# Will this change to a Trainium2 kernel pass its check?

The kernel runs 3 model parts in a row (amd135, samvit, qwen05) on the 8 cores of one Trainium2 chip. It is written with Tile and Bass and kept as a source tree under src/, which a build step joins into one file. The check builds it, runs it in the instruction-level simulator with the race detector on, and compares the outputs with a reference. The source before the change passes.

## The change

~~~diff
--- a/src/amd135/mlp.py
+++ b/src/amd135/mlp.py
@@ -47,7 +47,7 @@
 def act(k, r):
     t, s, a = k.t, k.s, k.act
     a.wait_ge(s.rs, 2 * r + 2)
-    a.wait_ge(s.hk, 8 * r)
+    a.wait_ge(s.hk, 8)
     for j in range(UNITS + 1):
         if j < UNITS:
             a.wait_ge(s.gu, 8 * r + 2 * j + 1)
--- a/src/common/consts.py
+++ b/src/common/consts.py
@@ -96,7 +96,7 @@
         k.sp.dma_start(t.hank32[32 * a : 32 * a + 32], src).then_inc(s.lh, 16)
 def spread_bias(k):
     t, s = k.t, k.s
-    k.pool.wait_ge(s.kl, 12)
+    k.pool.wait_ge(s.kl, 6)
     k.pool.wait_ge(s.lh, 32)
     for a in range(2):
         for i in range(4):
--- a/src/schedule.py
+++ b/src/schedule.py
@@ -40,13 +40,13 @@
     consts.load_turns(k)
     stream.fill_all(k, 1, first[1:3], used[1:])
     consts.load_masks(k)
+    consts.load_bias(k)
     gather.fetch(k, 0)
     stream.fill_all(k, 3, first[3:], used[3:])
     stream.fill_all(k, LOADS, second[0:3], used[LOADS:])
     gather.fetch(k, 1)
     stream.fill_all(k, LOADS + 3, second[3:], used[LOADS + 3 :])
     consts.load_later(k)
-    consts.load_bias(k)
     n, loads = sam_config.FIRST_LOAD, list(sam_plan.loads(k))
     stream.fill_all(k, n, loads[0:3], used[n:])
     k.sp.wait_ge(s.pvd, 24)
@@ -76,7 +76,7 @@
             if r == 0:
                 consts.build_masks(k)
             gather.keys_and_values(k, r)
-            if r == 1:
+            if r == 0:
                 consts.spread_bias(k)
             attend.emit(k, r)
             weight = lambda c, r=r: stream.row(k, *plan.narrow(r, plan.WO + c), 768)
~~~

## Review

The change alters three things: the act wait on hk in src/amd135/mlp.py, the kl wait in spread_bias, and the places of load_bias and spread_bias in src/schedule.py. Which queue steps and phases stand around the moved calls in src/schedule.py?

~~~text
$ cat -n src/schedule.py | sed -n '1,80p'
1	from concourse import mybir
2	from src.amd135 import attend, finish, gather, mlp, plan, qkv
3	from src.amd135.config import EPS, LAYERS, LOADS
4	from src.common import consts, halves, norm, out, pe, stream
5	from src.common.arena import RING
6	from src.common.kinds import BF, CORES, P
7	from src.qwen05 import begin, cache
8	from src.qwen05 import config as q_config
9	from src.qwen05 import finish as q_finish
10	from src.qwen05 import mix as q_mix
11	from src.qwen05 import mlp as q_mlp
12	from src.qwen05 import norm as q_norm
13	from src.qwen05 import out as q_out
14	from src.qwen05 import plan as q_plan
15	from src.qwen05 import qkv as q_qkv
16	from src.qwen05 import scores as q_scores
17	from src.samvit import attend as sam_attend
18	from src.samvit import config as sam_config
19	from src.samvit import finish as sam_finish
20	from src.samvit import mlp as sam_mlp
21	from src.samvit import plan as sam_plan
22	from src.samvit import qkv as sam_qkv
23	from src.samvit import swap
24	AMD135 = """ring kg vg kt eye mask maskw vecs cs csr x xb hT ra rb kr qr kT vA qT mE mL mT pT rs4 mix mixT sg hid hidT stat
25	xs brow hank turn mnew tabT vrow gains hank32 cs2 tq tabB kn hB rB pr po"""
26	SAMVIT = "ring eye vecs brow hank x xb hT kT vA qT mE mT pT rs4 mix mixT hid hidT stat lnst xs kp vp kn kpos xq hB pr po"
27	QWEN05 = """ring eye vecs turn ones ones32 mnew stat kpos xq pgh pgx yq qx qa qs qm qh qk qc qg qn vt ma mb mc nm d28 qw qwn rq qo
28	ph px sq hq yp ys yb yo"""
29	def first_meeting(k):
30	    t, nc = k.t, k.nc
31	    nc.gpsimd.memset(t.knock[:], 0.0)
32	    with k.tc.collective(replica_groups=[list(range(CORES))], shared_outs=[t.knocks[:]], sems=1) as cc:
33	        inc = cc.remote_dma_broadcast_einops(t.knocks[:], t.knock[:], remote_sem=cc.sems[0], repeat="R p f -> S p R f")
34	        cc.wait_inc(cc.sems[0], inc, acquire=[t.knocks[:]], block_collective=True)
35	def feed(k):
36	    s = k.s
37	    used = [None] * RING + plan.used(s, 0) + plan.used(s, 1)
38	    first, second = (list(plan.loads(k, r)) for r in range(LAYERS))
39	    stream.fill_all(k, 0, first[0:1], used)
40	    consts.load_turns(k)
41	    stream.fill_all(k, 1, first[1:3], used[1:])
42	    consts.load_masks(k)
43	    gather.fetch(k, 0)
44	    stream.fill_all(k, 3, first[3:], used[3:])
45	    stream.fill_all(k, LOADS, second[0:3], used[LOADS:])
46	    gather.fetch(k, 1)
47	    stream.fill_all(k, LOADS + 3, second[3:], used[LOADS + 3 :])
48	    consts.load_later(k)
49	    consts.load_bias(k)
50	    n, loads = sam_config.FIRST_LOAD, list(sam_plan.loads(k))
51	    stream.fill_all(k, n, loads[0:3], used[n:])
52	    k.sp.wait_ge(s.pvd, 24)
53	    cache.load(k)
54	def feed_more(k):
55	    s = k.s
56	    used, n, loads = plan.used(s, 0)[5:] + plan.used(s, 1) + sam_plan.used(s), sam_config.FIRST_LOAD, list(sam_plan.loads(k))
57	    k.sp.wait_ge(s.xa, 16)
58	    stream.fill_all(k, n + 3, loads[3:], used)
59	    k.sp.wait_ge(s.lpv, 16)
60	    stream.fill_all(k, q_config.FIRST_LOAD, q_plan.loads(k), used[3:])
61	def amd135(k):
62	    s = k.s
63	    shared = [d[:, :, :] for d in (*k.keys_all[0], *k.keys_all[1], *k.values_all)]
64	    tensors = k.used(AMD135) + shared
65	    with k.tc.tile_critical(done=k.ended(tensors, (s.ep, s.ea, s.ev, s.eg, s.es))):
66	        feed(k)
67	        for r in range(LAYERS):
68	            norm.rms(k, 2 * r, 2 * r, consts.gain(k, 6 * r), EPS)
69	            if r == 0:
70	                consts.build_turns(k)
71	                k.pe.wait_ge(s.ht, 2)
72	                pe.warm(k, 5, 8)
73	            qkv.products(k, r)
74	            qkv.turns(k, r)
75	            qkv.leave(k, r)
76	            if r == 0:
77	                consts.build_masks(k)
78	            gather.keys_and_values(k, r)
79	            if r == 1:
80	                consts.spread_bias(k)
~~~

The change alters the kl count of spread_bias from 12 to 6 and moves the load of its source. Which tiles and semaphores do load_bias and spread_bias touch in src/common/consts.py?

~~~text
$ cat -n src/common/consts.py | sed -n '50,125p'
50	    nc.gpsimd.memset(t.mT[:], 0.0)
51	    nc.gpsimd.memset(t.pT[:, 1], 0.0)
52	    nc.gpsimd.memset(t.ones[:], 1.0)
53	    nc.gpsimd.memset(t.ones32[:], 1.0)
54	    nc.gpsimd.memset(t.brow[:], 0.0)
55	def load_turns(k):
56	    t, s, ins = k.t, k.s, k.ins
57	    for j, name in enumerate(("amd135_cos", "amd135_sin")):
58	        turn = ins[name][:, :].rearrange("(j r i) f -> r j i f", r=CORES, i=16)
59	        k.sp.dma_start(t.cs2[:, j], turn[k.me]).then_inc(s.lt, 16)
60	def load_masks(k):
61	    t, s = k.t, k.s
62	    k.sp.dma_start(t.tq[:], k.tab_rows[k.me]).then_inc(s.lm, 16)
63	    k.sp.dma_start(t.tabB[:], k.tab_keys[:, :].broadcast_to([P, 512])).then_inc(s.lm, 16)
64	def build_turns(k):
65	    t, s, v = k.t, k.s, k.dve
66	    v.wait_ge(s.lt, 32)
67	    v.tensor_copy(t.cs[:, 0:2], t.cs2[:])
68	    v.tensor_scalar(t.cs[:, 2:4], t.cs2[:], 0.125, None, ALU.mult).then_inc(s.ct, 1)
69	    v.wait_ge(s.ct, 1)
70	def build_masks(k):
71	    t, s, v = k.t, k.s, k.dve
72	    v.wait_ge(s.lm, 32)
73	    v.tensor_scalar(t.mask[:], t.tabB[:].rearrange("p (r i) -> p r i", r=8), t.tq[:], NEG, ALU.is_gt, ALU.mult).then_inc(s.ct, 1)
74	    v.wait_ge(s.ct, 2)
75	    rows = t.mask[:, :, 0:32].rearrange("p r (u i) -> p u r i", u=2)
76	    v.tensor_copy(t.maskw[:].rearrange("p u (r i) -> p u r i", r=8), rows).then_inc(s.ct, 1)
77	    k.pe.wait_ge(s.ct, 3)
78	def load_later(k):
79	    t, s, ins, sp = k.t, k.s, k.ins, k.sp
80	    for name, col, n in GAINS:
81	        sp.dma_start(t.gains[:, col : col + n], ins[name][:].rearrange("(p c) -> p c", c=n)).then_inc(s.lc, 16)
82	    for name, _, row, n in CHUNKED:
83	        sp.dma_start(t.vrow[row : row + n, :], ins[name][:].rearrange("(n p) -> n p", p=P)).then_inc(s.lc, 16)
84	    for i, name in enumerate(("qwen05_cos", "qwen05_sin")):
85	        src = bass.AP(tensor=ins[name][:, :].tensor, offset=0, ap=[[32, 1], [0, 4], [1, 32]])
86	        dst = t.vrow[TURNS + i : TURNS + i + 1, :].rearrange("p (n e) -> p n e", n=4)
87	        sp.dma_start(dst, src).then_inc(s.lc, 16)
88	    sp.dma_start(t.tabT[:], k.tab_turn[:, :]).then_inc(s.lc, 16)
89	    for name, row, n in BROWS:
90	        sp.dma_start(t.brow[row : row + n, :], ins[name][:].rearrange("(n f) -> n f", f=768)).then_inc(s.lb, 16)
91	def load_bias(k):
92	    t, s = k.t, k.s
93	    bias = k.ins["samvit_pos_bias"][:, :]
94	    for a in range(2):
95	        src = bass.AP(tensor=bias.tensor, offset=2047 * a + 896 - 128 * (k.me % 2), ap=[[1, 32], [4094, 6], [1, 352]])
96	        k.sp.dma_start(t.hank32[32 * a : 32 * a + 32], src).then_inc(s.lh, 16)
97	def spread_bias(k):
98	    t, s = k.t, k.s
99	    k.pool.wait_ge(s.kl, 12)
100	    k.pool.wait_ge(s.lh, 32)
101	    for a in range(2):
102	        for i in range(4):
103	            out, src = t.hank[32 * i : 32 * i + 32, a], t.hank32[32 * a : 32 * a + 32, :, 32 * i : 32 * i + 256]
104	            k.pool.tensor_copy(out, src).then_inc(s.hk, 1)
105	            k.pool.wait_ge(s.hk, 4 * a + i + 1)
106	def build_later(k):
107	    t, s, v = k.t, k.s, k.dve
108	    k.pe.wait_ge(s.lc, 16 * 14)
109	    k.pe.wait_ge(s.ht, 8)
110	    columns = t.bank16(6)[:, 0:NROWS]
111	    k.pe.transpose(columns, t.vrow[0:NROWS, :], t.eye[0:NROWS, 0, 0:NROWS]).then_inc(s.lv2, 1)
112	    v.wait_ge(s.lv2, 1)
113	    v.tensor_scalar(t.vecs[:, 48:54], columns[:, 0:6], 0.125, None, ALU.mult)
114	    v.tensor_copy(t.vecs[:, 54:60], columns[:, 6:12])
115	    v.tensor_copy(t.vecs[:, 74:NVEC], columns[:, 12:NROWS]).then_inc(s.lv2, 1)
116	    v.tensor_copy(t.vecs[:, 24:48], t.gains[:, 24:48])
117	    v.tensor_copy(t.vecs[:, 60:74], t.gains[:, 60:74])
118	    v.tensor_copy(t.turn[:], t.tabT[:].rearrange("p (n f) -> p n f", n=5))
119	    own = t.eye[:, 1, 0:2].unsqueeze(1).broadcast_to([P, 7, 2])
120	    v.tensor_scalar(t.mnew[:].rearrange("p (g b) -> p g b", b=2), own, -NEG, NEG, ALU.mult, ALU.add)
121	    k.pe.wait_ge(s.lv2, 2)
122	def gain(k, col):
123	    return lambda c0, c1: k.t.vecs[:, col + c0 : col + c1].unsqueeze(2).broadcast_to([P, c1 - c0, P])
~~~

The change turns the act wait on hk from 8 * r into the constant 8, which raises it from 0 to 8 in layer 0 and leaves it at 8 in layer 1. Which tile does act write, and what does the wait on hk guard in src/amd135/mlp.py?

~~~text
$ cat -n src/amd135/mlp.py | sed -n '1,80p'
1	from src.amd135.plan import down, gate, up
2	from src.common.kinds import ACT, ALU
3	from src.common.pe import flips, wide
4	from src.common.stream import row
5	UNITS = 4
6	def emit(k, r):
7	    for j in range(UNITS):
8	        gate_up(k, r, j)
9	        if j:
10	            turn(k, r, j - 1)
11	    turn(k, r, UNITS - 1)
12	    product(k, r, 1)
13	    product(k, r, 0)
14	    act(k, r)
15	    dve(k, r)
16	def gate_up(k, r, j):
17	    t, s, pe = k.t, k.s, k.pe
18	    if j >= 2:
19	        pe.wait_ge(s.hid, 4 * r + j - 1)
20	        pe.wait_ge(s.hx, 8 * r + 8)
21	    for side, place in enumerate((gate, up)):
22	        for c in range(6):
23	            n, at = place(r, c)
24	            if j == 0:
25	                if side == 0 and c % 3 == 0:
26	                    pe.wait_ge(s.ht, 4 * r + 3 + c // 3)
27	                if c == 0:
28	                    pe.wait_ge(s.ld[n % 10], 32 * (n // 10 + 1))
29	            rows = (t.hT, t.hB)[j // 2][:, c]
30	            last = pe.matmul(t.bank(2 * (j % 2) + side), rows, row(k, n, at + 512 * (j % 2), 512), start=c == 0, stop=c == 5)
31	        last.then_inc(s.gu, 1)
32	def turn(k, r, j):
33	    t, s = k.t, k.s
34	    k.pe.wait_ge(s.hid, 4 * r + j + 1)
35	    if j >= 2:
36	        k.pe.wait_ge(s.hT2, 4 * r + j - 1)
37	    flips(k.pe, t.bank16(6 + j % 2), t.hid[:, j % 2], 0, 4, t.eye[:, 0], 4).then_inc(s.th, 1)
38	def product(k, r, side):
39	    t, s, pe = k.t, k.s, k.pe
40	    pe.wait_ge(s.hT2, 4 * r + 4)
41	    for c in range(8):
42	        n, at = down(r, c)
43	        if side == 1 and c == 0:
44	            pe.wait_ge(s.ld[n % 10], 32 * (n // 10 + 1))
45	        last = wide(pe, t.pair(2 * side), t.hidT[:, 8 * side + c], row(k, n, at, 768), c == 0, c == 7)
46	    last.then_inc(s.dn, 1)
47	def act(k, r):
48	    t, s, a = k.t, k.s, k.act
49	    a.wait_ge(s.rs, 2 * r + 2)
50	    a.wait_ge(s.hk, 8 * r)
51	    for j in range(UNITS + 1):
52	        if j < UNITS:
53	            a.wait_ge(s.gu, 8 * r + 2 * j + 1)
54	            if 4 * r + j >= 2:
55	                a.wait_ge(s.hid, 4 * r + j - 1)
56	            if j == 2:
57	                a.wait_ge(s.rx, r + 1)
58	            over = (t.stat[:, 1:2], t.rB[:])[j // 2]
59	            a.activation(t.sg[:, j % 2], t.bank(2 * (j % 2)), ACT.Silu, scale=over).then_inc(s.sg, 1)
60	        if j:
61	            a.wait_ge(s.th, 4 * r + j)
62	            dst = t.hidT[:, 4 * j - 4 : 4 * j].rearrange("p c n -> p (c n)")
63	            a.copy(dst, t.bank16(6 + (j - 1) % 2)[:, 0:512]).then_inc(s.hT2, 1)
64	def dve(k, r):
65	    t, s, v = k.t, k.s, k.dve
66	    for j in range(UNITS):
67	        v.wait_ge(s.gu, 8 * r + 2 * j + 2)
68	        v.wait_ge(s.sg, 4 * r + j + 1)
69	        if 4 * r + j >= 2:
70	            v.wait_ge(s.th, 4 * r + j - 1)
71	        up_, over = t.bank(2 * (j % 2) + 1), (t.stat[:, 1:2], t.rB[:])[j // 2]
72	        v.scalar_tensor_tensor(t.hid[:, j % 2, 0:512], up_, over, t.sg[:, j % 2], ALU.mult, ALU.mult).then_inc(s.hid, 1)
~~~

The change rests on the semaphores hk, kl and lh. Which lines of src/ increment, wait on or clear these three?

~~~text
$ grep -rnE 's\.(hk|kl|lh)\b|\b(hk|kl|lh)\b' src
src/common/signals.py:4:lk lv vr0 vr1 vf kl crd crl
src/common/signals.py:10:lc lb lh hk lv2 lt lm ct
src/common/consts.py:96:        k.sp.dma_start(t.hank32[32 * a : 32 * a + 32], src).then_inc(s.lh, 16)
src/common/consts.py:99:    k.pool.wait_ge(s.kl, 12)
src/common/consts.py:100:    k.pool.wait_ge(s.lh, 32)
src/common/consts.py:104:            k.pool.tensor_copy(out, src).then_inc(s.hk, 1)
src/common/consts.py:105:            k.pool.wait_ge(s.hk, 4 * a + i + 1)
src/amd135/mlp.py:50:    a.wait_ge(s.hk, 8 * r)
src/amd135/columns.py:10:        pe.wait_ge(s.kl, 6 * r + 2 * g + 2)
src/amd135/gather.py:22:        sp.wait_ge(s.kl, 6 * r)
src/amd135/gather.py:35:        k.pool.tensor_copy(out, src[:, hp]).then_inc(s.kl, 1)
~~~

The change moves the load and spread of the bias tiles. Which lines of src/ place, write or read hank32 and the tiles named with hank or bias?

~~~text
$ grep -rnE 'hank|bias' src
src/qwen05/qkv.py:19:    bias = t.vecs[:, B_QKV : B_QKV + 9].unsqueeze(2).broadcast_to([128, 9, 2])
src/qwen05/qkv.py:21:    v.tensor_tensor(t.qk[:], t.bank(2)[:, 0:18].rearrange("p (m b) -> p m b", b=2), bias, ALU.add).then_inc(s.qd, 1)
src/samvit/mlp.py:6:from src.samvit.qkv import bias
src/samvit/mlp.py:25:    wide(pe, t.pair(j % 2), bias(k, B_UP + j % 2), t.brow, True, False)
src/samvit/mlp.py:42:        wide(pe, pair, bias(k, B_DOWN), t.brow, True, False)
src/samvit/attend.py:14:        add(k.pe, banks[a], t.eye[:, 2], t.hank[:, a, 2 * g : 2 * g + 2], stop=True).then_inc(s.mx, 1)
src/samvit/attend.py:46:                key_bias = t.hank[:, a, 2 * g + hd, 128 * u : 128 * u + 128]
src/samvit/attend.py:47:                last = add(pe, out_, key_bias, t.eye[:, 2], stop=hd == 1 and u == 1)
src/samvit/qkv.py:15:    wide(pe, t.pair(1), bias(k, B_V), t.brow, True, False)
src/samvit/qkv.py:23:def bias(k, r):
src/schedule.py:25:xs brow hank turn mnew tabT vrow gains hank32 cs2 tq tabB kn hB rB pr po"""
src/schedule.py:26:SAMVIT = "ring eye vecs brow hank x xb hT kT vA qT mE mT pT rs4 mix mixT hid hidT stat lnst xs kp vp kn kpos xq hB pr po"
src/schedule.py:49:    consts.load_bias(k)
src/schedule.py:80:                consts.spread_bias(k)
src/schedule.py:116:        out.product(k, sam_config.ROUND, 0, weight, (sam_qkv.bias(k, sam_config.B_O), k.t.brow))
src/common/norm.py:28:def layer(k, n, i, need, gain, bias, eps):
src/common/norm.py:48:        g, b = t.vecs[:, gain + c : gain + c + 1], t.vecs[:, bias + c : bias + c + 1]
src/common/arena.py:17:    ("hank", [2, 6, 256], BF, None),
src/common/arena.py:47:    ("hank32", [6, 352], BF, "@hidT"),
src/common/consts.py:91:def load_bias(k):
src/common/consts.py:93:    bias = k.ins["samvit_pos_bias"][:, :]
src/common/consts.py:95:        src = bass.AP(tensor=bias.tensor, offset=2047 * a + 896 - 128 * (k.me % 2), ap=[[1, 32], [4094, 6], [1, 352]])
src/common/consts.py:96:        k.sp.dma_start(t.hank32[32 * a : 32 * a + 32], src).then_inc(s.lh, 16)
src/common/consts.py:97:def spread_bias(k):
src/common/consts.py:103:            out, src = t.hank[32 * i : 32 * i + 32, a], t.hank32[32 * a : 32 * a + 32, :, 32 * i : 32 * i + 256]
src/common/out.py:16:def product(k, r, part, weight, bias=None):
src/common/out.py:21:        if c == 0 and bias is not None:
src/common/out.py:22:            wide(k.pe, t.pair(0), *bias, True, False)
src/common/out.py:23:        last = wide(k.pe, t.pair(0), t.mixT[:, c], weight(c), c == 0 and bias is None, c == 5)
~~~

The grep showed hank32 placed at hidT in src/common/arena.py line 47, with 6 * 352 BF columns, and act writes hidT. The hazards are bytes under hank32 that are live in layer 0, the lost order against other writers, the kl count of 6, and a block on the sync or pool engine. Who else lies on these bytes?

~~~text
$ cat -n src/common/arena.py | sed -n '1,80p'
1	from concourse import mybir
2	from src.common.kinds import BF, F32, P
3	BYTES = {BF: 2, F32: 4}
4	RING, SLOT = 10, 6144
5	ROWS = [
6	    ("ring", [RING, SLOT], BF, None),
7	    ("kg", [8, 768], BF, None),
8	    ("vg", [8, 780], BF, None),
9	    ("kt", [6, 1024], BF, None),
10	    ("eye", [3, P], BF, None),
11	    ("mask", [8, 64], BF, None),
12	    ("maskw", [2, P], BF, None),
13	    ("vecs", [96], F32, None),
14	    ("brow", [768], BF, None),
15	    ("cs", [4, 32], F32, None),
16	    ("csr", [4, 32], F32, None),
17	    ("hank", [2, 6, 256], BF, None),
18	    ("turn", [5, P], BF, None),
19	    ("ones", [P], BF, None),
20	    ("ones32", [P], F32, None),
21	    ("mnew", [14], BF, None),
22	    ("tabT", [640], F32, None),
23	    ("vrow", [P], BF, None),
24	    ("gains", [76], BF, None),
25	    ("x", [768], F32, None),
26	    ("xb", [768], BF, None),
27	    ("hT", [6, P], BF, None),
28	    ("ra", [768], BF, None),
29	    ("rb", [768], BF, None),
30	    ("kr", [768], BF, None),
31	    ("qr", [768], BF, None),
32	    ("kT", [6, P], BF, None),
33	    ("vA", [12, 65], BF, None),
34	    ("qT", [6, P], BF, None),
35	    ("mE", [3, 66], BF, None),
36	    ("mL", [6], BF, None),
37	    ("mT", [3, P], BF, None),
38	    ("pT", [4, 2, 512], BF, None),
39	    ("rs4", [3, 4], F32, None),
40	    ("mix", [768], BF, None),
41	    ("mixT", [6, P], BF, None),
42	    ("sg", [2, 512], BF, "@pT"),
43	    ("hid", [2, 768], BF, "@pT+4096"),
44	    ("hidT", [24, P], BF, None),
45	    ("stat", [16], F32, None),
46	    ("lnst", [16], F32, None),
47	    ("hank32", [6, 352], BF, "@hidT"),
48	    ("hB", [6, P], BF, "@kr"),
49	    ("rB", [1], F32, None),
50	    ("pr", [768], F32, "@mix"),
51	    ("po", [768], F32, "@ra"),
52	    ("xs", [768], BF, "@qr"),
53	    ("kp", [2, 768], BF, "@kt"),
54	    ("vp", [2, 780], BF, "@kt+3072"),
55	    ("kn", [4, 1024], BF, "@kg"),
56	    ("kpos", [4, 8, P], BF, "@vg"),
57	    ("xq", [896], BF, "@kg+8192"),
58	    ("pgh", [8, 14], BF, "@kg+10240"),
59	    ("pgx", [8, 14], F32, "@kg+10496"),
60	    ("yq", [8, 112], F32, "@kt"),
61	    ("qx", [7, 2], F32, "@pT"),
62	    ("qa", [7, 2], F32, "@pT+64"),
63	    ("qs", [7, 2], F32, "@pT+128"),
64	    ("qm", [8], F32, "@pT+192"),
65	    ("qh", [7, 2], BF, "@pT+256"),
66	    ("qk", [9, 2], BF, "@pT+320"),
67	    ("qc", [30], F32, "@pT+384"),
68	    ("qg", [14, 2], BF, "@pT+512"),
69	    ("qn", [2], BF, "@pT+576"),
70	    ("vt", [P], BF, "@pT+640"),
71	    ("ma", [28], F32, "@pT+896"),
72	    ("mb", [28], F32, "@pT+1024"),
73	    ("mc", [28], BF, "@pT+1152"),
74	    ("nm", [1], F32, "@pT+1216"),
75	    ("d28", [28], BF, "@pT+1280"),
76	    ("qw", [2, 224], BF, "@pT+1344"),
77	    ("qwn", [2, 14], BF, "@pT+2240"),
78	    ("rq", [28], F32, "@pT+2304"),
79	    ("qo", [7, 2], BF, "@pT+2432"),
80	    ("ph", [7, 2], BF, "@pT+2496"),
~~~

The grep showed kl incremented in src/amd135/gather.py line 35 and waited for in line 22. How many increments does a layer give, and what else do the sync and pool engines do there?

~~~text
$ cat -n src/amd135/gather.py | sed -n '1,70p'
1	from src.amd135.config import LAYERS, PAIRS
2	from src.amd135.qkv import PIECES
3	from src.common import exchange
4	from src.common.kinds import BF, P
5	def buffers(k):
6	    shared = lambda name, shape: k.nc.dram_tensor(name, shape, BF, addr_space="Shared")
7	    k.keys_all = [[shared(f"keys{r}{g}", [P, 8, 256]) for g in range(PIECES)] for r in range(LAYERS)]
8	    k.values_all = [shared(f"values{r}", [P, 8, 780]) for r in range(LAYERS)]
9	def keys_and_values(k, r):
10	    t, s = k.t, k.s
11	    for g in range(PIECES):
12	        k.pool.wait_ge(s.kt, 3 * r + g + 1)
13	        piece = t.kT[:, 2 * g : 2 * g + 2].rearrange("p c n -> p (c n)")
14	        exchange.gather(k, k.keys_all[r][g][:, :, :], piece, s.ka[r][g], s.lk)
15	    k.pool.wait_ge(s.va, r + 1)
16	    exchange.gather_rows(k, k.values_all[r][:, :, :], t.vA[:].rearrange("p h e -> p (h e)"), (s.vr0, s.vr1)[r], s.lv)
17	    in_order(k, r)
18	def fetch(k, r):
19	    t, s, sp = k.t, k.s, k.sp
20	    if r:
21	        sp.wait_ge(s.pvd, 12 * r)
22	        sp.wait_ge(s.kl, 6 * r)
23	    for g in range(PIECES):
24	        sp.wait_ge(s.ka[r][g], exchange.SHARED)
25	        sp.dma_start(t.kg[:, :, 256 * g : 256 * g + 256], k.keys_all[r][g][:, :, :]).then_inc(s.kf[r][g], 16)
26	    sp.wait_ge((s.vr0, s.vr1)[r], exchange.SHARED)
27	    sp.dma_start(t.vg[:], k.values_all[r][:, :, :]).then_inc(s.vf, 16)
28	def in_order(k, r):
29	    t, s = k.t, k.s
30	    src = t.kg[:].rearrange("p r (h b i) -> p h b r i", h=PAIRS, b=8)
31	    for hp in range(PAIRS):
32	        if hp % 2 == 0:
33	            k.pool.wait_ge(s.kf[r][hp // 2], 16)
34	        out = t.kt[:, hp].rearrange("p (b r i) -> p b r i", b=8, r=8)
35	        k.pool.tensor_copy(out, src[:, hp]).then_inc(s.kl, 1)
36	def release(k):
37	    s = k.s
38	    k.pool.wait_ge(s.pvd, 12 * LAYERS)
39	    exchange.give_credits(k, s.crd, s.crl)
~~~

Lines 1 to 80 of src/common/arena.py put hank32 at hidT; the list was cut at line 80. kl has six increments a layer if PAIRS is 6. Where do cs2, tq and tabB, named in src/schedule.py line 25, lie?

~~~text
$ cat -n src/common/arena.py | sed -n '80,150p'
80	    ("ph", [7, 2], BF, "@pT+2496"),
81	    ("px", [7, 2], F32, "@pT+2560"),
82	    ("sq", [80], BF, "@pT+2624"),
83	    ("hq", [80], BF, "@pT+2816"),
84	    ("yp", [112], F32, "@pT+3008"),
85	    ("ys", [112], F32, "@pT+3456"),
86	    ("yb", [7, 16], BF, "@pT+3904"),
87	    ("yo", [896], BF, "@pT+4160"),
88	    ("tabA", [384], F32, "@hidT"),
89	    ("tabB", [512], F32, "@hidT+1536"),
90	    ("tq", [1], F32, "@hidT+3584"),
91	    ("cs2", [2, 32], BF, None),
92	    ("knock", [16], BF, None),
93	    ("knocks", [8, 16], BF, None),
94	]
95	BANKS = 8
96	class Arena:
97	    def __init__(self, nc):
98	        size, at = {}, {}
99	        top = 0
100	        for name, shape, kind, place in ROWS:
101	            n = BYTES[kind]
102	            for d in shape:
103	                n *= d
104	            size[name] = n
105	            if place is None:
106	                at[name] = top
107	                top += -(-n // 64) * 64
108	            else:
109	                host, _, more = place[1:].partition("+")
110	                at[name] = at[host] + int(more or 0)
111	        base = -(-nc.sbuf_base // 64) * 64
112	        self.slab = nc.alloc_sbuf_tensor("arena", [P, top + base - nc.sbuf_base], mybir.dt.uint8)
113	        self.names = [row[0] for row in ROWS]
114	        for name, shape, kind, _ in ROWS:
115	            setattr(self, name, nc.alloc_sbuf_tensor_at(name, [P, *shape], kind, offset=base + at[name]))
116	        self.pairs = [nc.alloc_psum_tensor(f"pair{i}", [P, 1024], F32) for i in range(BANKS // 2)]
117	    def bank(self, i):
118	        return self.pairs[i // 2][:, 512 * (i % 2) : 512 * (i % 2) + 512]
119	    def bank16(self, i):
120	        return self.bank(i).bitcast(BF)
121	    def pair(self, i):
122	        return self.pairs[i]
~~~

Lines 88 to 90 of src/common/arena.py put tabB at hidT+1536 and tq at hidT+3584, both inside the 6 * 352 * 2 = 4224 bytes of hank32. What values do PAIRS, PIECES, LAYERS and LOADS have?

~~~text
$ grep -rnE '^(LAYERS|PAIRS|PIECES|LOADS|CORES|EPS|ENGINES|.*PAIRS.*=)' src
src/qwen05/config.py:1:EPS = 1e-6
src/samvit/config.py:1:EPS = 1e-6
src/samvit/config.py:3:LOADS, FIRST_LOAD = 6, 12
src/common/sends.py:3:ENGINES = 4
src/common/kinds.py:8:CORES = 8
src/amd135/config.py:1:LAYERS = 2
src/amd135/config.py:2:LOADS = 6
src/amd135/config.py:3:EPS = 1e-6
src/amd135/config.py:4:PAIRS = 6
src/amd135/qkv.py:5:PIECES = 3
src/amd135/gather.py:30:    src = t.kg[:].rearrange("p r (h b i) -> p h b r i", h=PAIRS, b=8)
~~~

PAIRS is 6, so layer 0 gives six kl increments. The mask tiles are loaded in lines 60 to 63 of src/common/consts.py and read in line 73. Does stream.fill_all, which stands around these calls on the sync queue, wait on anything before the moved load?

~~~text
$ cat -n src/common/stream.py | sed -n '1,40p'
1	from src.common.arena import RING
2	def fill_all(k, first, loads, used):
3	    for i, pieces in enumerate(loads):
4	        fill(k, first + i, pieces, used[i])
5	def fill(k, n, pieces, used):
6	    assert len(pieces) == 2
7	    if used is not None:
8	        k.sp.wait_ge(*used)
9	    for at, src in pieces:
10	        rows, width = src.shape[1], src.shape[2]
11	        dst = k.t.ring[: src.shape[0], n % RING, at : at + rows * width].rearrange("p (r w) -> p r w", r=rows)
12	        k.sp.dma_start(dst, src).then_inc(k.s.ld[n % RING], 16)
13	def rows(matrix, count):
14	    return matrix.rearrange("(p c) w -> p c w", c=count)
15	def blocks(matrix, n):
16	    return matrix.rearrange("(j p c) w -> j p c w", p=128, c=n // 128)
17	def chunks(matrix):
18	    return matrix.rearrange("(c p) w -> p c w", p=128)
19	def row(k, n, at, width):
20	    return k.t.ring[:, n % RING, at : at + width]
~~~

stream.fill waits just where used is not None, which src/schedule.py line 37 sets to None for ten loads. The sync engine's waits are the other possible guard. Which lines of src/ let the sync engine wait before a load?

~~~text
$ grep -rnE 'sp\.wait_ge|s\.pvd' src
src/samvit/attend.py:65:    last.then_inc(s.pvd, 1)
src/schedule.py:52:    k.sp.wait_ge(s.pvd, 24)
src/schedule.py:57:    k.sp.wait_ge(s.xa, 16)
src/schedule.py:59:    k.sp.wait_ge(s.lpv, 16)
src/schedule.py:127:        k.sp.wait_ge(s.y0a, 32)
src/schedule.py:172:        k.sp.wait_ge(k.s.y1a, 32)
src/common/stream.py:8:        k.sp.wait_ge(*used)
src/common/softmax.py:31:        k.act.wait_ge(s.pvd, m - KEPT + 1)
src/common/softmax.py:41:    k.dve.wait_ge(s.pvd, done)
src/amd135/columns.py:48:    last.then_inc(s.pvd, 1)
src/amd135/gather.py:21:        sp.wait_ge(s.pvd, 12 * r)
src/amd135/gather.py:22:        sp.wait_ge(s.kl, 6 * r)
src/amd135/gather.py:24:        sp.wait_ge(s.ka[r][g], exchange.SHARED)
src/amd135/gather.py:26:    sp.wait_ge((s.vr0, s.vr1)[r], exchange.SHARED)
src/amd135/gather.py:38:    k.pool.wait_ge(s.pvd, 12 * LAYERS)
~~~

The grep showed that no line in src/ makes the sync engine wait on ct. In the lines read, the DVE reads tabB after the wait on lm 32 in build_masks. Which DVE waits stand ahead of build_masks in src/amd135/qkv.py, so that the read comes late?

~~~text
$ grep -rnE 'wait_ge|then_inc|def ' src/amd135/qkv.py
6:def products(k, r):
9:    pe.wait_ge(s.po, r)
13:                pe.wait_ge(s.ht, 4 * r + (1 if c == 0 else 2))
16:                pe.wait_ge(s.ld[n % 10], 32 * (n // 10 + 1))
21:        last.then_inc(s.qkv, 1)
25:def keys_side(k, r, g):
27:    k.pe.wait_ge(s.kr, 4 * r + g + 1)
29:        k.pe.wait_ge(s.kt, 3 * r + 1)
30:    flips(k.pe, t.bank16(6 + g % 2), t.kr, 2 * g, 2, t.eye[:, 0]).then_inc(s.tk, 1)
31:def queries_side(k, r):
33:    k.pe.wait_ge(s.kr, 4 * r + 4)
34:    k.pe.wait_ge(s.kt, 3 * r + 2)
35:    flips(k.pe, t.bank16(7), t.qr, 0, 6, t.eye[:, 0]).then_inc(s.tk, 1)
36:def turn(k, bank, which, c0, c1, out, n):
45:    v.tensor_tensor(b[:, :, 1], src[:, :, 0], sin, ALU.mult).then_inc(s.rp, 1)
46:    v.wait_ge(s.rp, n + 1)
47:    v.tensor_tensor(out[:, c0:c1], t.ra[:, c0:c1], t.rb[:, c0:c1], ALU.add).then_inc(s.kr, 1)
48:def turns(k, r):
50:    v.wait_ge(s.rs, 2 * r + 1)
51:    v.tensor_scalar(t.csr[:], t.cs[:], t.stat[:, 1:2], None, ALU.mult).then_inc(s.cs, 1)
52:    v.wait_ge(s.qkv, 3 * r + 1)
53:    v.wait_ge(s.cs, r + 1)
56:    v.wait_ge(s.qkv, 3 * r + 2)
57:    v.wait_ge(s.kr, 4 * r + 3)
59:    v.wait_ge(s.tk, 4 * r + 4)
60:    v.tensor_copy(t.qT[:].rearrange("p c n -> p (c n)"), t.bank16(7)[:, 0:768]).then_inc(s.qt, 1)
61:def leave(k, r):
63:    a.wait_ge(s.rs, 2 * r + 1)
65:        a.wait_ge(s.lk, 48 * r)
66:        a.wait_ge(s.lv, 16 * r)
68:        a.wait_ge(s.tk, 4 * r + g + 1)
70:        a.copy(dst, t.bank16(6 + g % 2)[:, 0:256]).then_inc(s.kt, 1)
71:    a.wait_ge(s.qkv, 3 * r + 3)
73:    a.activation(t.vA[:, :, 0:64], src, ACT.Copy, scale=t.stat[:, 1:2]).then_inc(s.va, 1)
~~~

src/amd135/qkv.py lines 50 to 60 showed the DVE waits of turns, such as qkv, kr and tk, which stand ahead of build_masks by src/schedule.py lines 74 to 77, so the mask read follows the first products.

## Verdict

1. The change issues load_bias straight after load_masks, spreads in layer 0 with kl at 6, and makes act wait for hk 8 in both layers.
2. Memory: src/common/arena.py places hank32 at hidT, 6 * 352 * 2 = 4224 bytes. tabB lies at hidT+1536 for 512 * 4 = 2048 bytes, tq at hidT+3584. Both are inside hank32, and hank32 uses partitions 0 to 63 of theirs.
3. Before, load_bias stood behind fetch(1), whose waits on pvd 12 and kl 6 came after layer 0 attention had used the masks.
4. Now the sync engine issues it with no wait: stream.fill waits only where used is not None, and the first ten entries are None. No sync wait on ct exists in src/.
5. build_masks on DVE waits for lm 32, then reads tabB and tq. Nothing orders the write to hank32 after that read. The order of the two loads themselves on the queue is open. This hazard fires: data race, with likely wrong masks.
6. hidT against hank32: act waits for hk 8 before writing hidT in layer 0, so the spread has read it. Closed.
7. kl: PAIRS is 6, so layer 0 gives six increments, on the pool itself. Closed.
8. Blocking: the pool waits for lh, and hk comes from the pool. No cycle was found.

Forecast: data race.

## The check

~~~text
tile_stack_amd135_samvit_qwen05.py: 43 modules, 1685 lines
E   concourse.bass_interp.WorkerRaceCondition: Worker process crashed during simulation: 1 (exit code 1), 2 (exit code 1), 3 (exit code 1), 4 (exit code 1), 5 (exit code 1), 6 (exit code 1), 7 (exit code 1), 8 (exit code 1)
E   Worker 1 raised bass_rust.RaceCondition: Single-core race (core 0)
E   WRITE(timed_kernel/hank32_135) without proper synchronization with prior op WRITE(timed_kernel/tq_178) that updates lm to 16, but this WRITE only waited on lm >= 0. Both are SDMA packets (numbered per (queue, engine) ring, over the whole run, in the order their producers registered them): prior is packets on HWDGE queue of SP (qSPDynamicHW) engines 0,1,2,3,4,5,6,7,8,9,10,11,12,13,14,15 (#9 on engine 0); current is packets on HWDGE queue of SP (qSPDynamicHW) engines 0,1,2,3,4,5,6,7,8,9,10,11,12,13,14,15 (#11 on engine 0): the two DMAs spray these bytes over their engines differently (or the simulator does not know which engine moves which byte of one of them, as for a DMA transpose, or for engines the software DGE chose from a cursor the simulator does not know): some byte both touch may ride one engine in the earlier DMA and another in the later, so no ring position is credited. Remedy: wait the earlier DMA's semaphore before issuing the later one.
E   Prior Instruction I-215 :  SP DMACopy wait:S[DVE_88]>=1 out=[dt.float32@timed_kernel/tq_178_set:[[1, 128], [1, 1]], R64[SP_bcreg0_lo:SP_bcreg0_hi]] in=[dt.float32@tab_rows_set:R[SP_tmp_7739][[1, 128], [1, 1]], R64[SP_bcreg0_lo:SP_bcreg0_hi]] queue=qSPDynamicHW mode=Copy oob_is_err=True cce_op=AluOpType.bypass single_packet=False ant_dge_precooked=True  update:S[lm]+=16 layer=timed_kernel
E   Current Instruction I-217 :  SP DMACopy out=[dt.bfloat16@timed_kernel/hank32_135_set:[[2112, 32], [352, 6], [1, 352]], R64[SP_bcreg0_lo:SP_bcreg0_hi]] in=[dt.bfloat16@samvit_pos_bias_set:R[SP_tmp_7749][[1, 32], [4094, 6], [1, 352]], R64[SP_bcreg0_lo:SP_bcreg0_hi]] queue=qSPDynamicHW mode=Copy oob_is_err=True cce_op=AluOpType.bypass single_packet=False ant_dge_precooked=True  update:S[lh]+=16 layer=timed_kernel
E   Prior WRITE AP: PhysicalAccessPattern(ap=[[1, 128], [1, 1]], offset=0, dtype=dt.float32, dynamic_ap_info=None, memref='timed_kernel/tq_178', memsetref='timed_kernel/tq_178_set', shape_register=None, bass_ap=None)
E   Current WRITE AP: PhysicalAccessPattern(ap=[[2112, 32], [352, 6], [1, 352]], offset=0, dtype=dt.bfloat16, dynamic_ap_info=None, memref='timed_kernel/hank32_135', memsetref='timed_kernel/hank32_135_set', shape_register=None, bass_ap=None)
E   Shadow view of prior WRITE:149
E   Shadow view of current WRITE:168
E   Prior Instruction Traceback:
E     File "test_sim_stack_amd135_samvit_qwen05.py", line 1161, in test_tile_stack_amd135_samvit_qwen05
E       _rtest()
E     File "test_sim_stack_amd135_samvit_qwen05.py", line 867, in test_tile_stack_amd135_samvit_qwen05
E       _ret = tile_stack_amd135_samvit_qwen05_kernel(tc, ins, outs)
E     File "src/main.py:20, in tile_stack_amd135_samvit_qwen05_kernel
E       schedule__run(common_ctx__Ctx(tc, ins, outs))
E     File "src/schedule.py:166, in schedule__run
E       schedule__amd135(k)
E     File "src/schedule.py:66, in schedule__amd135
E       schedule__feed(k)
E     File "src/schedule.py:42, in schedule__feed
E       common_consts__load_masks(k)
E     File "src/common/consts.py:62, in common_consts__load_masks
E       k.sp.dma_start(t.tq[:], k.tab_rows[k.me]).then_inc(s.lm, 16)
E   Current Instruction Traceback:
E     File "test_sim_stack_amd135_samvit_qwen05.py", line 1161, in test_tile_stack_amd135_samvit_qwen05
E       _rtest()
E     File "test_sim_stack_amd135_samvit_qwen05.py", line 867, in test_tile_stack_amd135_samvit_qwen05
E       _ret = tile_stack_amd135_samvit_qwen05_kernel(tc, ins, outs)
E     File "src/main.py:20, in tile_stack_amd135_samvit_qwen05_kernel
E       schedule__run(common_ctx__Ctx(tc, ins, outs))
E     File "src/schedule.py:166, in schedule__run
E       schedule__amd135(k)
E     File "src/schedule.py:66, in schedule__amd135
E       schedule__feed(k)
E     File "src/schedule.py:43, in schedule__feed
E       common_consts__load_bias(k)
E     File "src/common/consts.py:96, in common_consts__load_bias
E       k.sp.dma_start(t.hank32[32 * a : 32 * a + 32], src).then_inc(s.lh, 16)
E   caused by RuntimeError: in instruction I-217: OpDebugInfo(OpDebugInfoData { op_name: None, tensorizer_id: None, filename: Some("tile_stack_amd135_samvit_qwen05.py"), lineno: Some(780), bass_funcname: Some("common_consts__load_bias"), kernel_name: Some("test_tile_stack_amd135_samvit_qwen05:timed_kernel"), 
E   (The other workers' errors are in this exception's `raised`, and on stderr.)
1 failed
~~~

## Finding the cause

The check reported a data race between the loads of tq and hank32 on the sync queue, the pair left open in the forecast, with lm waited for at 0. tabA at hidT, line 88 of src/common/arena.py, was not traced. Does any line of src/ use tabA, or the tables tab_rows and tab_keys?

~~~text
$ grep -rnE 'tabA|tab_rows|tab_keys' src
src/common/arena.py:88:    ("tabA", [384], F32, "@hidT"),
src/common/consts.py:23:    b = nc.inline_tensor(keys[None, :], name="tab_keys")
src/common/consts.py:29:    c = nc.inline_tensor(rows, name="tab_rows")
src/common/consts.py:33:    a, k.tab_keys, k.tab_rows, k.tab_turn = tables(nc)
src/common/consts.py:37:    nc.scalar.dma_start(t.tabA[:], a[:, :])
src/common/consts.py:44:    v.tensor_copy(t.eye[:], t.tabA[:].rearrange("p (n f) -> p n f", n=3))
src/common/consts.py:62:    k.sp.dma_start(t.tq[:], k.tab_rows[k.me]).then_inc(s.lm, 16)
src/common/consts.py:63:    k.sp.dma_start(t.tabB[:], k.tab_keys[:, :].broadcast_to([P, 512])).then_inc(s.lm, 16)
~~~

A guard placed on the sync engine must not hold back loads that the DVE needs before ct reaches 2. Which ring loads does src/amd135/plan.py give to the products of layer 0?

~~~text
$ grep -rnE . src/amd135/plan.py
1:from src.amd135.config import LOADS
2:from src.common.stream import blocks, chunks, rows
3:WK, WQ, WV, WO = 0, 6, 12, 18
4:def narrow(r, c):
5:    return LOADS * r + c // 8, 768 * (c % 8)
6:def gate(r, c):
7:    return LOADS * r + 3, 1024 * c
8:def up(r, c):
9:    return LOADS * r + 4, 1024 * c
10:def down(r, c):
11:    return LOADS * r + 5, 768 * c
12:def loads(k, r):
13:    w = {n: rows(k.ins["amd135_w_" + n][r], 6) for n in ("q", "k", "v", "gate", "up")}
14:    wo, wd = chunks(k.ins["amd135_w_o"][r]), blocks(k.ins["amd135_w_down"][r], 512)
15:    yield (0, w["k"]), (6 * 768, w["q"][:, 0:2])
16:    yield (0, w["q"][:, 2:6]), (4 * 768, w["v"][:, 0:4])
17:    yield (0, w["v"][:, 4:6]), (2 * 768, wo)
18:    for name in ("gate", "up"):
19:        yield (0, w[name][:, 0:3]), (3 * 1024, w[name][:, 3:6])
20:    yield (0, wd[0]), (4 * 768, wd[1])
21:def used(s, r):
22:    return [(s.qkv, 3 * r + 2), (s.qkv, 3 * r + 3), (s.o, r + 1), (s.gu, 8 * r + 8), (s.gu, 8 * r + 8), (s.dn, 2 * r + 2)]
~~~

The waits in src/amd135/qkv.py were shown by grep without their loop bounds. Which rows do products use, and does anything in lines 1 to 75 depend on ring loads behind fetch of layer 0?

~~~text
$ cat -n src/amd135/qkv.py | sed -n '1,75p'
1	from src.amd135.plan import WK, WQ, WV, narrow
2	from src.common.kinds import ACT, ALU, P
3	from src.common.pe import flips, wide
4	from src.common.stream import row
5	PIECES = 3
6	def products(k, r):
7	    t, s, pe = k.t, k.s, k.pe
8	    ready = -1
9	    pe.wait_ge(s.po, r)
10	    for i, (first, pair) in enumerate(((WK, 0), (WQ, 2), (WV, 1))):
11	        for c in range(6):
12	            if i == 0 and c in (0, 3):
13	                pe.wait_ge(s.ht, 4 * r + (1 if c == 0 else 2))
14	            n, at = narrow(r, first + c)
15	            if n > ready:
16	                pe.wait_ge(s.ld[n % 10], 32 * (n // 10 + 1))
17	                ready = n
18	            last = wide(pe, t.pair(pair), t.hT[:, c], row(k, n, at, 768), c == 0, c == 5)
19	            if i == 1 and c in (2, 4):
20	                keys_side(k, r, c // 2 - 1)
21	        last.then_inc(s.qkv, 1)
22	        if i == 1:
23	            keys_side(k, r, 2)
24	    queries_side(k, r)
25	def keys_side(k, r, g):
26	    t, s = k.t, k.s
27	    k.pe.wait_ge(s.kr, 4 * r + g + 1)
28	    if g == 2:
29	        k.pe.wait_ge(s.kt, 3 * r + 1)
30	    flips(k.pe, t.bank16(6 + g % 2), t.kr, 2 * g, 2, t.eye[:, 0]).then_inc(s.tk, 1)
31	def queries_side(k, r):
32	    t, s = k.t, k.s
33	    k.pe.wait_ge(s.kr, 4 * r + 4)
34	    k.pe.wait_ge(s.kt, 3 * r + 2)
35	    flips(k.pe, t.bank16(7), t.qr, 0, 6, t.eye[:, 0]).then_inc(s.tk, 1)
36	def turn(k, bank, which, c0, c1, out, n):
37	    t, s, v = k.t, k.s, k.dve
38	    h = (c1 - c0) // 64
39	    quarter = lambda ap: ap.rearrange("p (h t e) -> p h t e", t=2, e=32)
40	    src, a, b = quarter(t.pair(bank)[:, c0:c1]), quarter(t.ra[:, c0:c1]), quarter(t.rb[:, c0:c1])
41	    cos = t.csr[:, 2 * which].unsqueeze(1).unsqueeze(1).broadcast_to([P, h, 2, 32])
42	    sin = t.csr[:, 2 * which + 1].unsqueeze(1).broadcast_to([P, h, 32])
43	    v.tensor_tensor(a, src, cos, ALU.mult)
44	    v.scalar_tensor_tensor(b[:, :, 0], src[:, :, 1], -1.0, sin, ALU.mult, ALU.mult)
45	    v.tensor_tensor(b[:, :, 1], src[:, :, 0], sin, ALU.mult).then_inc(s.rp, 1)
46	    v.wait_ge(s.rp, n + 1)
47	    v.tensor_tensor(out[:, c0:c1], t.ra[:, c0:c1], t.rb[:, c0:c1], ALU.add).then_inc(s.kr, 1)
48	def turns(k, r):
49	    t, s, v = k.t, k.s, k.dve
50	    v.wait_ge(s.rs, 2 * r + 1)
51	    v.tensor_scalar(t.csr[:], t.cs[:], t.stat[:, 1:2], None, ALU.mult).then_inc(s.cs, 1)
52	    v.wait_ge(s.qkv, 3 * r + 1)
53	    v.wait_ge(s.cs, r + 1)
54	    for g in range(PIECES):
55	        turn(k, 0, 0, 256 * g, 256 * g + 256, t.kr, 4 * r + g)
56	    v.wait_ge(s.qkv, 3 * r + 2)
57	    v.wait_ge(s.kr, 4 * r + 3)
58	    turn(k, 2, 1, 0, 768, t.qr, 4 * r + 3)
59	    v.wait_ge(s.tk, 4 * r + 4)
60	    v.tensor_copy(t.qT[:].rearrange("p c n -> p (c n)"), t.bank16(7)[:, 0:768]).then_inc(s.qt, 1)
61	def leave(k, r):
62	    t, s, a = k.t, k.s, k.act
63	    a.wait_ge(s.rs, 2 * r + 1)
64	    if r:
65	        a.wait_ge(s.lk, 48 * r)
66	        a.wait_ge(s.lv, 16 * r)
67	    for g in range(PIECES):
68	        a.wait_ge(s.tk, 4 * r + g + 1)
69	        dst = t.kT[:, 2 * g : 2 * g + 2].rearrange("p c n -> p (c n)")
70	        a.copy(dst, t.bank16(6 + g % 2)[:, 0:256]).then_inc(s.kt, 1)
71	    a.wait_ge(s.qkv, 3 * r + 3)
72	    src = t.pair(1)[:, 0:768].rearrange("p (h e) -> p h e", e=64)
73	    a.activation(t.vA[:, :, 0:64], src, ACT.Copy, scale=t.stat[:, 1:2]).then_inc(s.va, 1)
~~~

The grep showed tabA read by src/common/consts.py line 44 on v in setup, and src/amd135/plan.py with src/amd135/qkv.py showed that loads 0 to 2 hold the q, k and v weights. The sync engine can therefore wait for ct 2 without holding back what the masks need. Does the check pass with that wait and the bias load behind the layer 0 fetch?

The message names the WRITE of hank32 (I-217) against the WRITE of tq (I-215), both DMAs on the sync queue, with lm waited for at 0. src/common/arena.py puts hank32 at hidT for 4224 bytes, over tabB at hidT+1536 and tq at hidT+3584. The added src/schedule.py line 43 issues load_bias directly behind load_masks, and the queue gives no order because the two spread their bytes over engines differently. The same bytes are read by build_masks at src/common/consts.py line 73, which increments ct to 2. The old place, behind fetch of layer 1, had waits on pvd 12 and kl 6. A sync wait for ct 2 orders both loads and the read, since DVE waited for lm 32 first.

~~~diff
--- a/src/schedule.py
+++ b/src/schedule.py
@@ -40,8 +40,9 @@
     consts.load_turns(k)
     stream.fill_all(k, 1, first[1:3], used[1:])
     consts.load_masks(k)
+    gather.fetch(k, 0)
+    k.sp.wait_ge(s.ct, 2)
     consts.load_bias(k)
-    gather.fetch(k, 0)
     stream.fill_all(k, 3, first[3:], used[3:])
     stream.fill_all(k, LOADS, second[0:3], used[LOADS:])
     gather.fetch(k, 1)
~~~

The kernel likely passes. The sync engine waits for ct 2 after the layer 0 fetch, when loads 0 to 2 have fed the products; the spread still ends in layer 0 before act writes hidT. A leftover risk is a race of the hank32 load with another user of those bytes.

~~~text
tile_stack_amd135_samvit_qwen05.py: 43 modules, 1686 lines
Relative error of output 0 in the simulator: 5.981e-03
Relative error of output 1 in the simulator: 7.603e-03
Relative error of output 2 in the simulator: 8.294e-03
1 passed
~~~

The fix was run again with one part left out at a time (lines of the changed kernel):
- src/schedule.py:43: needed; without it: E   concourse.bass_interp.WorkerRaceCondition: Worker process crashed during simulation: 1 (exit code 1), 2 (exit code 1), 3 (exit code 1), 4 (exit code 1), 5 (exit code 1), 6 (exit code 1), 7 (exit c
- src/schedule.py:44: needed; without it: E   concourse.bass_interp.WorkerRaceCondition: Worker process crashed during simulation: 1 (exit code 1), 2 (exit code 1), 3 (exit code 1), 4 (exit code 1), 5 (exit code 1), 6 (exit code 1), 7 (exit c

## Why

In src/common/arena.py, hank32 lies at hidT and spans 4224 bytes, over tabB at hidT+1536 and tq at hidT+3584. The change issues load_bias directly behind load_masks on the sync queue, with no wait between them. The run raised RaceCondition for the write of hank32 against the write of tq. build_masks also reads both tables, and nothing ordered that read before the new load; the runs do not isolate this second hazard. With load_bias behind gather.fetch(k, 0) and a sync wait for ct 2, the check passed; without that wait it ended in WorkerRaceCondition, the pair not shown.

In these runs the hank32 load failed directly behind the mask loads, and held behind a sync wait met after the mask read: pvd 12 before the change, ct 2 in the version that passed.

Read before the verdict: src/schedule.py:1-80, src/common/consts.py:50-125, src/amd135/mlp.py:1-80, src/common/arena.py:1-80, src/amd135/gather.py:1-70, src/common/arena.py:80-150, src/common/stream.py:1-40.
